# Will this change to a Trainium2 kernel pass its check?

The kernel runs 3 model parts in a row (glmedge, zamba, falcon3) on the 8 cores of one Trainium2 chip. It is written with Tile and Bass and kept as a source tree under src/, which a build step joins into one file. The check builds it, runs it in the instruction-level simulator with the race detector on, and compares the outputs with a reference. The source before the change passes.

## The change

~~~diff
--- a/src/common/sems.py
+++ b/src/common/sems.py
@@ -8,7 +8,7 @@
     oproj_pe oproj_dve oproj_act ss_pe ss_dve
     ffn_pe ffn_dve ffn_act down_pe down_dve down_act add_pe x2_dve x2_act
     zc_dve zc_act zp_pe zu_dve zn_dve dt_pe dt_dve dt_act run_pe run_dve run_tp run_act
-    cv_pe cv_act cv_dve lk_pe lk_act vd_pe vd_dve z_pe z_dve z_act
+    cv_pe cv_act cv_dve lk_pe lk_act vd_pe vd_dve z_pe zs_dve z_dve z_act
     fd_pe fd_act fd_dve mx_pe gt_dve gt_act zo_pe zo_dve zo_act za_pe x3_dve
     kt_pe kt_dve kt_act fx_dve fx_act fx_pool fx_pe x3_here fin_here
     out_pe out_act y_sent yo_done sent told
--- a/src/common/vectors.py
+++ b/src/common/vectors.py
@@ -14,7 +14,7 @@
         k.sp.dma_start(out=tile[:], in_=k.ins["glmedge_" + name].rearrange("(b p) i -> p b i", p=128)).then_inc(k.s.angles, 16)
 def load(k):
     t, ins = k.t, k.ins
-    put = lambda out, source: k.pool.dma_start(out=out, in_=source).then_inc(k.s.small, 16)
+    put = lambda out, source: k.sp.dma_start(out=out, in_=source).then_inc(k.s.small, 16)
     put(t.xown[:], ins["glmedge_x"].rearrange("(b p) d -> p b d", p=128)[:, :, bass.ds(k.pid * 256, 256)])
     for row, n, name in ((GM, 2, "glmedge_g_m"), (ZA, 2, "zamba_g_a"), (GO, 4, "zamba_g_o"), (FA, 2, "falcon3_g_a")):
         put(t.rows[row:row + n, :], ins[name].rearrange("(m p) -> m p", p=128))
--- a/src/falcon3/final.py
+++ b/src/falcon3/final.py
@@ -10,7 +10,7 @@
     a, b = (t.fsum[:, i, :].rearrange("p (h n i) -> p n h i", h=2, n=16) for i in range(2))
     k.dve.tensor_tensor(out=t.fy[:], in0=a, in1=b, op=OP.add).then_inc(s.fx_dve, 1)
     k.pe.wait_ge(s.fx_dve, 25)
-    k.pe.wait_ge(s.z_dve, 6)
+    k.pe.wait_ge(s.z_dve, 3)
     k.pe.wait_ge(s.fd_act, 12)
     for j, bank in enumerate(BANKS):
         ps = k.bank[bank].bitcast(BF16)
--- a/src/falcon3/loads.py
+++ b/src/falcon3/loads.py
@@ -1,4 +1,4 @@
-from src.common import exchange, stream
+from src.common import stream
 from src.falcon3 import plan
 def _cache(k, slots, name, free):
     out = []
@@ -8,7 +8,6 @@
         out.append((slot, free[i], [(to[:, a:a + 4, :], of[:, a:a + 4, :]) for a in (0, 4)]))
     return out
 def keys(k):
-    k.sp.wait_ge(k.s.recv[exchange.X2][2], 16)
     return _cache(k, plan.K, "k_past", (None, (k.s.down_pe, 12)))
 def loads(k):
     s, w = k.s, lambda name: k.ins["falcon3_" + name].rearrange("(k p) c -> p k c", p=128)
--- a/src/glmedge/down.py
+++ b/src/glmedge/down.py
@@ -1,15 +1,19 @@
 from src.common import exchange, norm, outputs, partial, stream, vectors
 from src.common.types import AF, OP
-from src.glmedge import plan
+from src.glmedge import ffn, plan
 def project(k, b, span):
     t, s = k.t, k.s
     if (b, span[0]) == (0, 0):
         for i in range(3):
             k.pe.wait_ge(s.full[plan.WD[i]], plan.FULL_WD[i])
-        k.pe.wait_ge(s.ffn_dve, 21)
+        k.pe.wait_ge(s.att_pt, 3)
+        k.pe.wait_ge(s.att_mix, 3)
+        k.pe.wait_ge(s.ss_dve, 2)
+    if span[0] == 0:
+        k.pe.wait_ge(s.ffn_dve, ffn.READY[b])
     weights = lambda j: stream.view(k, plan.WD[j // 2], 2, 2048)[:, j % 2, :]
     features = [t.hid[:, j, b * 128:(b + 1) * 128] for j in range(6)]
-    partial.groups(k, b, b, span, (0, 1, 2, 3), weights, features, (s.down_pe, s.down_act, s.down_dve))
+    partial.groups(k, b, b, span, (0, 1, 2), weights, features, (s.down_pe, s.down_act, s.down_dve))
     if span[-1] == 3:
         k.pool.wait_ge(s.down_act, 2 * b + 2)
         k.pool.wait_ge(s.down_dve, 2 * b + 2)
@@ -17,7 +21,7 @@
 def add(k, b):
     t, s, cols, ps = k.t, k.s, slice(b * 128, (b + 1) * 128), k.bank[6 + b % 2]
     k.pe.wait_ge(s.recv[exchange.PART][b], 16)
-    k.pe.wait_ge(s.ffn_dve, 17)
+    k.pe.wait_ge(s.ffn_dve, 17 if b else 14)
     if b == 2:
         k.pe.wait_ge(s.ss_dve, 4)
     partial.add(k, exchange.PART, b, ps[:, 0:256]).then_inc(s.add_pe, 1)
--- a/src/glmedge/ffn.py
+++ b/src/glmedge/ffn.py
@@ -1,12 +1,9 @@
 from src.common import exchange, matmul, norm, stream
 from src.common.types import AF, OP
 from src.glmedge import plan
-BLOCK_BANKS = (4, 6, 7)
-BANKS = {2: (0, 1), 3: (2, 3), 4: (4, 6), 5: (0, 1)}
-def _x(k, c, b):
-    return exchange.place(k, exchange.X1, b)[:, c // 2, c % 2 * 128:c % 2 * 128 + 128]
-def _weights(k, up, j):
-    return stream.area(k, plan.WGU[j // 3], 3, 2, 16, 384)[:, up, :, j % 3 * 128:j % 3 * 128 + 128]
+STEPS = ((0, 0), (1, 0), (0, 1), (1, 1), (2, 0), (2, 1))
+READY = (9, 12, 18)
+BANKS = ((4, 6), (7, 3))
 def statistics(k, b):
     k.act.preload_act_table_set(norm.TABLE)
     k.act.wait_ge(k.s.recv[exchange.X1][b], 16)
@@ -14,54 +11,35 @@
 def spread(k, b):
     k.pe.wait_ge(k.s.own_act, 2)
     norm.spread(k, 3 + b, 5, 3 * b + 9)
-def project_block(k, b):
-    s = k.s
-    if b == 0:
+def project(k, f):
+    s, (b, half) = k.s, STEPS[f]
+    if f in (0, 2):
         for up in range(2):
-            k.pe.wait_ge(s.full[plan.WGU[0] + up], 32)
+            k.pe.wait_ge(s.full[plan.WGU[half] + up], 32)
+    if f == 0:
         k.pe.wait_ge(s.att_act, 6)
-    k.pe.wait_ge(s.recv[exchange.X1][b], 16)
-    for up in range(2):
-        for j in range(2):
-            w = _weights(k, up, j)
-            pairs = [(w[:, c, :], _x(k, c, b)) for c in range(16)]
-            last = matmul.run(k, k.bank[BLOCK_BANKS[b]][:, (2 * up + j) * 128:(2 * up + j + 1) * 128], pairs)
-    last.then_inc(s.ffn_pe, 1)
-def project(k, j):
-    s = k.s
-    if j == 2:
-        k.pe.wait_ge(s.att_mix, 3)
-    elif j == 3:
+    elif f == 1:
         k.pe.wait_ge(s.ss_dve, 3)
     else:
-        k.pe.wait_ge(s.ffn_dve, {4: 5, 5: 11}[j])
+        k.pe.wait_ge(s.ffn_dve, 3 * f - 4)
+    k.pe.wait_ge(s.recv[exchange.X1][b], 16)
+    x, w = exchange.place(k, exchange.X1, b), stream.area(k, plan.WGU[half], 3, 2, 16, 384)
     for up in range(2):
-        if j == 3:
-            k.pe.wait_ge(s.full[plan.WGU[1] + up], 32)
-        w, ps = _weights(k, up, j), k.bank[BANKS[j][up]]
-        for b in range(3):
-            last = matmul.run(k, ps[:, b * 128:(b + 1) * 128], [(w[:, c, :], _x(k, c, b)) for c in range(16)])
+        for j in range(3):
+            pairs = [(w[:, up, c, j * 128:(j + 1) * 128], x[:, c // 2, c % 2 * 128:c % 2 * 128 + 128]) for c in range(16)]
+            last = matmul.run(k, k.bank[BANKS[f % 2][up]][:, j * 128:(j + 1) * 128], pairs)
         last.then_inc(s.ffn_pe, 1)
-def _finish(k, step, silu, gs, us, out):
-    k.act.wait_ge(k.s.ffn_dve, 3 * step + 1)
-    k.act.activation(silu, gs, AF.Silu).then_inc(k.s.ffn_act, 1)
-    k.dve.wait_ge(k.s.ffn_act, step + 1)
-    k.dve.wait_ge(k.s.ffn_dve, 3 * step + 2)
-    k.dve.tensor_tensor(out=out, in0=silu, in1=us, op=OP.mult).then_inc(k.s.ffn_dve, 1)
-def activate_block(k, b):
-    t, s, i, ps = k.t, k.s, b % 2, k.bank[BLOCK_BANKS[b]]
-    pair = lambda a: a.rearrange("p (j t) -> p j t", j=2)
-    bc = t.bc[:, 3 + b, :].unsqueeze(1).to_broadcast([128, 2, 128])
+def activate(k, f):
+    t, s, i, (b, half) = k.t, k.s, f % 2, STEPS[f]
+    three = lambda a: a.rearrange("p (j t) -> p j t", j=3)
+    bc = t.bc[:, 3 + b, :].unsqueeze(1).to_broadcast([128, 3, 128])
     k.dve.wait_ge(s.bc_act, 4 + b)
-    k.dve.wait_ge(s.ffn_pe, b + 1)
     for up, to in ((0, t.gs), (1, t.us)):
-        k.dve.tensor_tensor(out=pair(to[:, i, 0:256]), in0=pair(ps[:, up * 256:up * 256 + 256]), in1=bc, op=OP.mult).then_inc(s.ffn_dve, 1)
-    _finish(k, b, pair(t.silu[:, i, 0:256]), pair(t.gs[:, i, 0:256]), pair(t.us[:, i, 0:256]), t.hid[:, 0:2, b * 128:(b + 1) * 128])
-def activate(k, j):
-    t, s, i, step = k.t, k.s, (j + 1) % 2, j + 1
-    rows = t.bc[:, 3:6, :].rearrange("p b t -> p (b t)")
-    for up, to in ((0, t.gs), (1, t.us)):
-        k.dve.wait_ge(s.ffn_pe, 2 * j + up)
-        k.dve.tensor_tensor(out=to[:, i], in0=k.bank[BANKS[j][up]][:, 0:384], in1=rows, op=OP.mult).then_inc(s.ffn_dve, 1)
-    _finish(k, step, t.silu[:, i], t.gs[:, i], t.us[:, i], t.hid[:, j, :])
+        k.dve.wait_ge(s.ffn_pe, 2 * f + up + 1)
+        k.dve.tensor_tensor(out=three(to[:, i]), in0=three(k.bank[BANKS[i][up]][:, 0:384]), in1=bc, op=OP.mult).then_inc(s.ffn_dve, 1)
+    k.act.wait_ge(s.ffn_dve, 3 * f + 1)
+    k.act.activation(t.silu[:, i], t.gs[:, i], AF.Silu).then_inc(s.ffn_act, 1)
+    k.dve.wait_ge(s.ffn_act, f + 1)
+    k.dve.wait_ge(s.ffn_dve, 3 * f + 2)
+    k.dve.tensor_tensor(out=t.hid[:, 3 * half:3 * half + 3, b * 128:(b + 1) * 128], in0=three(t.silu[:, i]), in1=three(t.us[:, i]), op=OP.mult).then_inc(s.ffn_dve, 1)
 
--- a/src/glmedge/qkv.py
+++ b/src/glmedge/qkv.py
@@ -1,22 +1,23 @@
 from src.common import consts, matmul, stream
 from src.common.types import AF, OP
 from src.glmedge import plan
-def project(k, b, part):
+def project(k, b, i):
     t, s, ps = k.t, k.s, k.bank[2 + b % 2]
     kv, q = stream.view(k, plan.WKV, 2, 16, 128), stream.view(k, plan.WQ, 16, 256)
-    x = t.xg[:, :, b * 128:(b + 1) * 128]
-    if part == 0:
+    x, out = t.xg[:, :, b * 128:(b + 1) * 128], ps[:, i * 128:(i + 1) * 128]
+    if i == 0:
         if b == 0:
             k.pe.wait_ge(s.full[plan.WKV], 32)
-            k.pe.wait_ge(s.full[plan.WQ], 32)
         elif b == 2:
             k.pe.wait_ge(s.v_act, 1)
         k.pe.wait_ge(s.prep_dve, 4 * b + 4)
-        for i, w in enumerate((kv[:, 0], q[:, :, 0:128])):
-            matmul.run(k, ps[:, i * 128:(i + 1) * 128], [(w[:, c, :], x[:, c, :]) for c in range(16)])
+    elif (i, b) == (1, 0):
+        k.pe.wait_ge(s.full[plan.WQ], 32)
+    if i < 3:
+        w = kv[:, 0] if i == 0 else q[:, :, i * 128 - 128:i * 128]
+        matmul.run(k, out, [(w[:, c, :], x[:, c, :]) for c in range(16)])
         return
-    matmul.run(k, ps[:, 256:384], [(q[:, c, 128:256], x[:, c, :]) for c in range(16)])
-    matmul.run(k, ps[:, 384:512], [(x[:, c, :], kv[:, 1, c, :]) for c in range(16)]).then_inc(s.qkv_pe, 1)
+    matmul.run(k, out, [(x[:, c, :], kv[:, 1, c, :]) for c in range(16)]).then_inc(s.qkv_pe, 1)
     k.act.wait_ge(s.qkv_pe, b + 1)
     if b == 2:
         k.act.wait_ge(s.qkv_dve, 3)
--- a/src/schedule.py
+++ b/src/schedule.py
@@ -15,9 +15,10 @@
     for b in range(3):
         prep.fetch(k, b)
     vectors.angles(k)
-    for layer_loads in (loads.first, loads.early, vectors.steps, loads.late, zloads.early, floads.keys, floads.loads, floads.last):
+    stream.emit(k, loads.first(k))
+    vectors.load(k)
+    for layer_loads in (loads.early, vectors.steps, loads.late, zloads.early, zloads.last, floads.keys, floads.loads, floads.last):
         stream.emit(k, layer_loads(k))
-    vectors.load(k)
     k.act.preload_act_table_set(norm.TABLE)
     consts.emit(k)
     prep.gain(k)
@@ -31,30 +32,34 @@
     norm.spread(k, 0, 5, 6, 3)
     prep.scale_tables(k)
     prep.warm(k, 40)
-    qkv.project(k, 0, 0)
-    qkv.project(k, 0, 1)
+    for i in range(4):
+        qkv.project(k, 0, i)
     qkv.values(k, 0)
     qkv.project(k, 1, 0)
     qkv.rotate(k, 0)
     qkv.project(k, 1, 1)
-    qkv.values(k, 1)
+    qkv.project(k, 1, 2)
     attention.scores(k, 0)
     attention.exponents(k, 0)
     attention.divide(k, 0)
-    prep.own(k)
+    qkv.project(k, 1, 3)
+    qkv.values(k, 1)
     qkv.project(k, 2, 0)
     qkv.rotate(k, 1)
     attention.transpose(k, 0)
     qkv.project(k, 2, 1)
+    attention.mix(k, 0)
+    qkv.project(k, 2, 2)
     attention.scores(k, 1)
-    attention.mix(k, 0)
     attention.exponents(k, 1)
+    attention.divide(k, 1)
+    qkv.project(k, 2, 3)
+    qkv.values(k, 2)
+    attention.transpose(k, 1)
     qkv.rotate(k, 2)
-    qkv.values(k, 2)
-    attention.divide(k, 1)
+    attention.mix(k, 1)
+    prep.own(k)
     attention.scores(k, 2)
-    attention.transpose(k, 1)
-    attention.mix(k, 1)
     attention.exponents(k, 2)
     attention.divide(k, 2)
     oproj.project(k, 0)
@@ -62,56 +67,65 @@
     attention.mix(k, 2)
     oproj.residual(k, 0)
     oproj.project(k, 1)
+    oproj.hand_over(k, 0)
     oproj.residual(k, 1)
-    oproj.hand_over(k, 0)
     oproj.project(k, 2)
+    oproj.hand_over(k, 1)
     oproj.residual(k, 2)
-    oproj.hand_over(k, 1)
+    ffn.statistics(k, 0)
+    ffn.project(k, 0)
     oproj.hand_over(k, 2)
     oproj.tell(k)
-    ffn.statistics(k, 0)
-    ffn.project_block(k, 0)
     ffn.spread(k, 0)
-    ffn.activate_block(k, 0)
+    ffn.activate(k, 0)
     for b in (1, 2):
         ffn.statistics(k, b)
-        ffn.project_block(k, b)
+        ffn.project(k, b)
         ffn.spread(k, b)
-        ffn.activate_block(k, b)
-    for j in range(2, 6):
-        ffn.project(k, j)
-        ffn.activate(k, j)
+        ffn.activate(k, b)
+    ffn.project(k, 3)
+    ffn.activate(k, 3)
+    down.project(k, 0, FRONT + REAR)
+    ffn.project(k, 4)
+    ffn.activate(k, 4)
+    down.project(k, 1, FRONT)
+    down.add(k, 0)
+    down.project(k, 1, REAR)
+    ffn.project(k, 5)
+    down.hand_over(k, 0)
+    ffn.activate(k, 5)
     zprep.emit(k)
-    down.project(k, 0, FRONT + REAR)
-    down.project(k, 1, FRONT + REAR)
-    down.add(k, 0)
     down.project(k, 2, FRONT)
-    down.hand_over(k, 0)
+    down.add(k, 1)
     down.project(k, 2, REAR)
-    down.add(k, 1)
+    down.hand_over(k, 1)
 def zamba_front(k):
     project.statistics(k, 0)
-    project.project(k, 0, 0)
-    down.hand_over(k, 1)
-    project.project(k, 0, 1)
+    for part in range(2):
+        project.project(k, 0, part)
     dt.project(k, 0)
+    project.spread(k, 0)
+    project.scale(k, 0)
+    project.gate(k, 0, 0)
     down.add(k, 2)
     down.tell(k)
-    project.spread(k, 0)
-    project.scale(k, 0)
-    project.statistics(k, 1)
-    project.project(k, 1, 0)
+    project.gate(k, 0, 1)
     down.hand_over(k, 2)
     for b in range(2):
         down.store(k, b)
-    project.project(k, 1, 1)
+    project.statistics(k, 1)
+    for part in range(2):
+        project.project(k, 1, part)
     dt.project(k, 1)
     project.spread(k, 1)
     project.scale(k, 1)
     zprep.factors(k)
+    project.gate_scale(k, 0)
+    for part in range(2):
+        project.gate(k, 1, part)
     project.statistics(k, 2)
-    project.project(k, 2, 0)
-    project.project(k, 2, 1)
+    for part in range(2):
+        project.project(k, 2, part)
     dt.project(k, 2)
     dt.softplus(k)
     project.spread(k, 2)
@@ -124,8 +138,6 @@
     for i in range(4, 6):
         conv.convolve(k, i)
     link.products(k)
-    for part in range(2):
-        project.gate(k, 0, part)
     for r in range(3):
         link.values(k, r)
 def zamba_back(k):
@@ -134,7 +146,7 @@
         scan.fade(k, 0, g, 0)
         turn(g)
     project.gate_silu(k, 0)
-    project.gate(k, 1, 0)
+    project.gate_scale(k, 1)
     scan.mix(k, 0, 0)
     scan.mix(k, 0, 1)
     gate.emit(k, 0)
@@ -151,13 +163,13 @@
     turn(5, 6)
     scan.fade(k, 1, 1, 1)
     turn(7, 8)
-    project.gate(k, 1, 1)
+    project.gate(k, 2, 0)
     project.gate_silu(k, 1)
     scan.mix(k, 1, 0)
     scan.mix(k, 1, 1)
     gate.emit(k, 1)
-    for part in range(2):
-        project.gate(k, 2, part)
+    project.gate(k, 2, 1)
+    project.gate_scale(k, 2)
     project.gate_silu(k, 2)
     zoproj.add(k, 0)
     turn(9, 10)
--- a/src/zamba/dt.py
+++ b/src/zamba/dt.py
@@ -3,7 +3,7 @@
 def project(k, b):
     s = k.s
     if b == 0:
-        k.pe.wait_ge(s.ffn_dve, 16)
+        k.pe.wait_ge(s.ffn_dve, 17)
         k.pe.wait_ge(s.steps, 16)
     x = exchange.place(k, exchange.X2, b)
     pairs = [(x[:, c // 2, c % 2 * 128:c % 2 * 128 + 128], k.t.wdt[:, c, :]) for c in range(16)]
--- a/src/zamba/gate.py
+++ b/src/zamba/gate.py
@@ -12,7 +12,7 @@
     k.dve.wait_ge(s.gt_dve, 4 * b + 1)
     k.dve.tensor_tensor(out=t.ga[:], in0=k.bank[4][:], in1=t.skipv[:], op=OP.add).then_inc(s.gt_dve, 1)
     k.dve.wait_ge(s.gt_dve, 4 * b + 2)
-    k.dve.wait_ge(s.z_dve, 2 * b + 2)
+    k.dve.wait_ge(s.z_dve, b + 1)
     k.dve.wait_ge(s.gt_act, b)
     k.dve.tensor_tensor(out=t.gg[:], in0=t.ga[:], in1=t.sz[:, b % 2, :], op=OP.mult).then_inc(s.gt_dve, 1)
     k.dve.wait_ge(s.gt_dve, 4 * b + 3)
--- a/src/zamba/loads.py
+++ b/src/zamba/loads.py
@@ -1,5 +1,5 @@
 import concourse.bass as bass
-from src.common import stream
+from src.common import exchange, stream
 from src.zamba import plan
 def _halves(k, slots, of, free):
     out = []
@@ -12,11 +12,14 @@
     u, pair = k.ins["zamba_w_u"].rearrange("(k p) c -> p k c", p=128), k.pid // 2
     to = stream.view(k, plan.PG, 16, 128)
     out = [(plan.PG, (s.oproj_pe, 3), [(to[:, :, 64 * i:64 * i + 64], u[:, :, bass.ds(pair * 64 + c, 64)]) for i, c in enumerate((4096, 4352))])]
-    out += _halves(k, plan.V, u[:, :, bass.ds(k.pid * 512, 512)], ((s.qkv_pe, 3), (s.ffn_pe, 5)))
+    out += _halves(k, plan.V, u[:, :, bass.ds(k.pid * 512, 512)], ((s.qkv_pe, 3), (s.ffn_pe, 10)))
     out += _halves(k, plan.Z, k.ins["zamba_w_z"].rearrange("(k p) c -> p k c", p=128), (None, None))
-    of = k.ins["zamba_w_o"].rearrange("(j p) c -> p j c", p=128)
+    return out
+def last(k):
+    k.sp.wait_ge(k.s.recv[exchange.X2][2], 16)
+    of, out = k.ins["zamba_w_o"].rearrange("(j p) c -> p j c", p=128), []
     for i, slot in enumerate(plan.O):
         to = stream.view(k, slot, 2, 2048)
-        out.append((slot, (s.ffn_pe, 11), [(to[:, j], of[:, 2 * i + j]) for j in range(2)]))
+        out.append((slot, None, [(to[:, j], of[:, 2 * i + j]) for j in range(2)]))
     return out
 
--- a/src/zamba/plan.py
+++ b/src/zamba/plan.py
@@ -1,6 +1,7 @@
 from src.common.types import BF16, F32
 PLAN = [
-    ("diag", "scratch", 0, [128, 5, 4, 128], BF16), ("zs", "scratch", 0, [128, 512], F32), ("sz", "scratch", 2048, [128, 2, 512], BF16),
+    ("diag", "scratch", 0, [128, 5, 4, 128], BF16), ("sz", "scratch", 2048, [128, 2, 512], BF16),
+    ("zs", "gather", 20576, [128, 2, 512], BF16),
     ("skipv", "scratch", 4096, [128, 512], BF16),
     ("u", "scratch", 5120, [128, 5, 388], BF16), ("pz", "scratch", 5120, [128, 4, 512], BF16),
     ("uT", "scratch", 9216, [128, 4, 384], BF16), ("pg", "scratch", 12288, [64, 2, 384], BF16), ("link", "scratch", 13824, [128, 3, 384], BF16),
--- a/src/zamba/prep.py
+++ b/src/zamba/prep.py
@@ -4,7 +4,7 @@
 def emit(k):
     t, s = k.t, k.s
     made = lambda i: i.then_inc(s.zc_dve, 1)
-    k.dve.wait_ge(s.ffn_dve, 21)
+    k.dve.wait_ge(s.ffn_dve, 18)
     k.dve.wait_ge(s.own_act, 2)
     for b in range(5):
         for j in range(4):
--- a/src/zamba/project.py
+++ b/src/zamba/project.py
@@ -43,25 +43,30 @@
         if b == 0:
             for i in range(2):
                 k.pe.wait_ge(s.full[plan.Z[i]], plan.FULL_Z[i])
-            k.pe.wait_ge(s.cv_dve, 3)
-        else:
-            k.pe.wait_ge(s.z_dve, 2 * b - 1)
+        k.pe.wait_ge(s.x2_dve, 4)
+        k.pe.wait_ge(s.ss_dve, 5)
+        k.pe.wait_ge(s.zs_dve, b)
     for j in (2 * part, 2 * part + 1):
-        last = matmul.run(k, k.bank[0][:, j * 128:(j + 1) * 128], [(_weights(k, plan.Z, c, slice(j * 128, j * 128 + 128)), _x(k, c, b)) for c in range(16)])
+        last = matmul.run(k, k.bank[7][:, j * 128:(j + 1) * 128], [(_weights(k, plan.Z, c, slice(j * 128, j * 128 + 128)), _x(k, c, b)) for c in range(16)])
     if part:
         last.then_inc(s.z_pe, 1)
+def gate_scale(k, b):
+    t, s = k.t, k.s
+    k.dve.wait_ge(s.z_pe, b + 1)
+    k.dve.wait_ge(s.x2_dve, 9)
+    if b == 2:
+        k.dve.wait_ge(s.z_dve, 1)
+    k.dve.tensor_tensor(out=t.zs[:, b % 2, :].rearrange("p (j t) -> p j t", j=4), in0=k.bank[7].rearrange("p (j t) -> p j t", j=4),
+                        in1=t.bc[:, b, :].unsqueeze(1).to_broadcast([128, 4, 128]), op=OP.mult).then_inc(s.zs_dve, 1)
 def gate_silu(k, b):
     t, s = k.t, k.s
-    k.dve.wait_ge(s.z_pe, b + 1)
-    k.dve.wait_ge(s.z_dve, 2 * b)
+    k.act.wait_ge(s.zs_dve, b + 1)
+    k.act.wait_ge(s.cv_dve, 6)
+    k.act.wait_ge(s.z_dve, b)
+    k.act.activation(t.th[:], t.zs[:, b % 2, :], AF.Tanh, scale=0.5).then_inc(s.z_act, 1)
+    k.dve.wait_ge(s.z_act, b + 1)
     k.dve.wait_ge(s.cv_pe, 6)
-    k.dve.tensor_tensor(out=t.zs[:].rearrange("p (j t) -> p j t", j=4), in0=k.bank[0][:].rearrange("p (j t) -> p j t", j=4),
-                        in1=t.bc[:, b, :].unsqueeze(1).to_broadcast([128, 4, 128]), op=OP.mult).then_inc(s.z_dve, 1)
-    k.act.wait_ge(s.z_dve, 2 * b + 1)
-    k.act.wait_ge(s.cv_dve, 6)
-    k.act.activation(t.th[:], t.zs[:], AF.Tanh, scale=0.5).then_inc(s.z_act, 1)
-    k.dve.wait_ge(s.z_act, b + 1)
     if b == 2:
         k.dve.wait_ge(s.gt_dve, 3)
-    k.dve.scalar_tensor_tensor(out=t.sz[:, b % 2, :], in0=t.th[:], scalar=1.0, in1=t.zs[:], op0=OP.add, op1=OP.mult).then_inc(s.z_dve, 1)
+    k.dve.scalar_tensor_tensor(out=t.sz[:, b % 2, :], in0=t.th[:], scalar=1.0, in1=t.zs[:, b % 2, :], op0=OP.add, op1=OP.mult).then_inc(s.z_dve, 1)
 
~~~

## Review

The diff moves the tile zs from scratch to offset 20576 of gather, adds zs_dve, and sends the z projection to bank 7. Which tiles lie at which offsets of the scratch and gather areas, according to the plan lines?

~~~text
$ grep -rnE '"(gather|scratch)"|gather|\[128, [0-9, ]+\], (BF16|F32)\)' src
src/common/norm.py:4:    ("ss", "state", 13824, [128, 12], F32), ("rs", "state", 13888, [128, 12], F32), ("eight", "state", 13952, [128, 8], F32),
src/common/norm.py:5:    ("bc", "state", 9216, [128, 6, 128], F32),
src/common/norm.py:7:def gathered(k, n, parts, width, eps):
src/common/outputs.py:2:PLAN = [("nat", "state", 12288, [128, 3, 256], BF16)]
src/common/arena.py:16:    "const": (CONST, STATE), "state": (STATE, MESSAGE), "message": (MESSAGE, GATHER), "gather": (GATHER, WEIGHTS),
src/common/arena.py:17:    "weights": (WEIGHTS, KEYS), "keys": (KEYS, SCRATCH), "scratch": (SCRATCH, END),
src/common/arena.py:33:    psum = nc.alloc_psum_tensor("psum", [128, 8, 512], F32)
src/common/stream.py:6:    ("late", "gather", exchange.SPARE, [128, SLOT_BYTES // 2], BF16),
src/common/consts.py:3:    ("ident", "const", 0, [128, 128], BF16), ("identf", "const", 256, [128, 128], F32), ("tri", "const", 768, [128, 128], F32),
src/common/consts.py:4:    ("onesf", "const", 1280, [128, 128], F32), ("ones", "const", 1792, [128, 128], BF16), ("mask", "const", 2048, [128, 128], BF16),
src/common/consts.py:5:    ("maskT", "const", 2304, [128, 128], BF16), ("perm", "const", 2560, [128, 128], BF16), ("pick", "const", 2816, [128, 8, 128], BF16),
src/common/consts.py:6:    ("eps6", "const", 6112, [128, 1], F32), ("eps5", "const", 6144, [128, 1], F32),
src/common/util.py:4:from concourse.kernels.custom_comms.mesh import tile_mesh_allgather_device, tile_mesh_alltoall_device
src/common/util.py:43:    def gather(self, every, mine):
src/common/util.py:45:        tile_mesh_allgather_device(self.tc, every, mine, "R p c -> S p R c", replica_groups=GROUPS)
src/common/util.py:77:        self.gather(every[:], mine[:].rearrange("p b c -> p (b c)"))
src/common/vectors.py:4:    ("rows", "const", 4864, [32, 128], BF16), ("vec", "const", 5120, [128, 32], F32), ("heads", "const", 5248, [128, 3, 8], BF16),
src/common/vectors.py:5:    ("gain", "const", 5312, [128, 16], BF16), ("gainf", "const", 5344, [128, 16], F32), ("wdt", "const", 5408, [128, 16, 8], BF16),
src/common/vectors.py:6:    ("cosn", "const", 5664, [128, 3, 32], BF16), ("sinn", "const", 5856, [128, 3, 32], BF16), ("xown", "state", 12288, [128, 3, 256], BF16),
src/common/exchange.py:10:    ("g_mix", "gather", 0, [128, 3, 8, 256], BF16), ("g_x2", "gather", 0, [128, 3, 8, 258], BF16),
src/common/exchange.py:11:    ("g_x1", "gather", 12384, [128, 3, 8, 258], BF16), ("g_part", "gather", 24768, [128, 3, 8, 258], BF16),
src/common/exchange.py:12:    ("m_mix", "message", 0, [128, 3, 256], BF16), ("m_x1", "message", 1536, [128, 3, 258], BF16),
src/common/exchange.py:13:    ("m_x2", "message", 3104, [128, 3, 258], BF16), ("m_part", "message", 4672, [128, 2, 8, 258], BF16),
src/zamba/layer.py:53:        env.gather(xA[:], msg[:])
src/zamba/layer.py:136:        env.gather(gA[:], msg2[:])
src/zamba/project.py:28:    norm.gathered(k, 6 + b, exchange.sums(k, exchange.X2, b), 2048, k.t.eps5)
src/zamba/plan.py:3:    ("diag", "scratch", 0, [128, 5, 4, 128], BF16), ("zs", "scratch", 0, [128, 512], F32), ("sz", "scratch", 2048, [128, 2, 512], BF16),
src/zamba/plan.py:4:    ("skipv", "scratch", 4096, [128, 512], BF16),
src/zamba/plan.py:5:    ("u", "scratch", 5120, [128, 5, 388], BF16), ("pz", "scratch", 5120, [128, 4, 512], BF16),
src/zamba/plan.py:6:    ("uT", "scratch", 9216, [128, 4, 384], BF16), ("pg", "scratch", 12288, [64, 2, 384], BF16), ("link", "scratch", 13824, [128, 3, 384], BF16),
src/zamba/plan.py:7:    ("vd", "scratch", 16128, [128, 3, 512], BF16), ("ez", "scratch", 19200, [128, 2, 512], BF16),
src/zamba/plan.py:8:    ("ga", "state", 0, [128, 512], BF16), ("gg", "state", 1024, [128, 512], BF16), ("gq", "state", 2048, [128, 4, 128], BF16),
src/zamba/plan.py:9:    ("zy", "state", 3072, [128, 2, 128], F32), ("nrun", "state", 4096, [128, 384], BF16), ("th", "state", 4864, [128, 512], BF16),
src/zamba/plan.py:10:    ("dx", "state", 5888, [128, 3, 8], F32), ("dl", "state", 5984, [128, 3, 8], F32), ("dt", "state", 6080, [128, 3, 8], F32),
src/zamba/plan.py:11:    ("dh", "state", 6176, [128, 3, 8], F32), ("da", "state", 6272, [128, 3, 8], F32), ("dr", "state", 6368, [128, 3, 8], F32),
src/zamba/plan.py:12:    ("split", "state", 6464, [128, 2, 3, 24], BF16), ("ea", "state", 6752, [128, 8], F32), ("skip", "state", 6784, [128, 4], BF16),
src/zamba/plan.py:13:    ("go", "state", 6816, [128, 4], BF16), ("run", "state", 6848, [128, 384], BF16),
src/zamba/plan.py:14:    ("mg", "message", 0, [128, 2, 4, 128], BF16),
src/zamba/plan.py:15:    ("x3", "message", 12928, [128, 2, 384], BF16),
src/zamba/oproj.py:25:    norm.gathered(k, 9 + b, exchange.sums(k, exchange.ZPART, b), 4096, t.eps5)
(63 lines in all)
~~~

The printed lines place g_x1 at gather 12384, and the diff places zs at 20576, inside g_x1; the listing stopped at 40 of 63 lines, so glmedge, falcon3 and the value of SPARE remain unshown. Where does SPARE lie, and what sends into the g_x1 and g_x2 areas?

~~~text
$ cat -n src/common/exchange.py | sed -n '1,75p'
1	from src.common.types import BF16, F32, GROUPS, I32
2	MIX, X1, PART, X2, ZPART = range(5)
3	KIND = ("mix", "x1", "part", "x2", "zpart")
4	TO_EACH = (False, False, True, False, True)
5	WIDTH = (256, 258, 258, 258, 258)
6	BYTES = 3 * 3 * 8 * 258 * 2
7	SPARE = 12384
8	CREDITS = 2
9	PLAN = [
10	    ("g_mix", "gather", 0, [128, 3, 8, 256], BF16), ("g_x2", "gather", 0, [128, 3, 8, 258], BF16),
11	    ("g_x1", "gather", 12384, [128, 3, 8, 258], BF16), ("g_part", "gather", 24768, [128, 3, 8, 258], BF16),
12	    ("m_mix", "message", 0, [128, 3, 256], BF16), ("m_x1", "message", 1536, [128, 3, 258], BF16),
13	    ("m_x2", "message", 3104, [128, 3, 258], BF16), ("m_part", "message", 4672, [128, 2, 8, 258], BF16),
14	]
15	def place(k, kind, b):
16	    return (k.t.g_mix, k.t.g_x1, k.t.g_part, k.t.g_x2, k.t.g_part)[kind][:, b]
17	def sums(k, kind, b):
18	    return place(k, kind, b)[:, :, 256:258].bitcast(F32).rearrange("p r o -> p (r o)")
19	def send(k, kind, b, message, sent, first=False):
20	    to = place(k, kind, b)[:, :, 0:message.shape[-1]].bitcast(I32)
21	    way = dict(rearrange="R p S c -> S p R c") if TO_EACH[kind] else dict(repeat="R p c -> S p R c")
22	    k.pool.remote_dma_broadcast_einops(to, message.bitcast(I32), remote_sem=k.s.recv[kind][b], local_sem=sent, bir_kernel_barrier=GROUPS if first else None, **way)
23	def tell(k, c, kind):
24	    k.pool.remote_sem_update_broadcast(k.s.credit[c], k.s.told, release=[place(k, kind, b) for b in range(3)])
~~~

In which order does the old schedule.py emit the calls around the zamba gate, conv, link and scan steps?

~~~text
$ cat -n src/schedule.py | sed -n '88,167p'
88	    down.project(k, 2, FRONT)
89	    down.hand_over(k, 0)
90	    down.project(k, 2, REAR)
91	    down.add(k, 1)
92	def zamba_front(k):
93	    project.statistics(k, 0)
94	    project.project(k, 0, 0)
95	    down.hand_over(k, 1)
96	    project.project(k, 0, 1)
97	    dt.project(k, 0)
98	    down.add(k, 2)
99	    down.tell(k)
100	    project.spread(k, 0)
101	    project.scale(k, 0)
102	    project.statistics(k, 1)
103	    project.project(k, 1, 0)
104	    down.hand_over(k, 2)
105	    for b in range(2):
106	        down.store(k, b)
107	    project.project(k, 1, 1)
108	    dt.project(k, 1)
109	    project.spread(k, 1)
110	    project.scale(k, 1)
111	    zprep.factors(k)
112	    project.statistics(k, 2)
113	    project.project(k, 2, 0)
114	    project.project(k, 2, 1)
115	    dt.project(k, 2)
116	    dt.softplus(k)
117	    project.spread(k, 2)
118	    project.scale(k, 2)
119	    down.store(k, 2)
120	    dt.run(k)
121	    for i in range(4):
122	        conv.convolve(k, i)
123	    dt.turn(k)
124	    for i in range(4, 6):
125	        conv.convolve(k, i)
126	    link.products(k)
127	    for part in range(2):
128	        project.gate(k, 0, part)
129	    for r in range(3):
130	        link.values(k, r)
131	def zamba_back(k):
132	    turn = lambda *which: [keys.turn(k, i) for i in which]
133	    for g in range(2):
134	        scan.fade(k, 0, g, 0)
135	        turn(g)
136	    project.gate_silu(k, 0)
137	    project.gate(k, 1, 0)
138	    scan.mix(k, 0, 0)
139	    scan.mix(k, 0, 1)
140	    gate.emit(k, 0)
141	    scan.fade(k, 1, 0, 0)
142	    turn(2)
143	    scan.fade(k, 1, 0, 1)
144	    turn(3, 4)
145	    zoproj.project(k, 0, FRONT)
146	    gate.sums(k, 0)
147	    zoproj.project(k, 0, REAR)
148	    for b in range(3):
149	        outputs.arrived(k, 0, b)
150	    scan.fade(k, 1, 1, 0)
151	    turn(5, 6)
152	    scan.fade(k, 1, 1, 1)
153	    turn(7, 8)
154	    project.gate(k, 1, 1)
155	    project.gate_silu(k, 1)
156	    scan.mix(k, 1, 0)
157	    scan.mix(k, 1, 1)
158	    gate.emit(k, 1)
159	    for part in range(2):
160	        project.gate(k, 2, part)
161	    project.gate_silu(k, 2)
162	    zoproj.add(k, 0)
163	    turn(9, 10)
164	    tokens.emit(k)
165	    for r in range(3):
166	        scan.fade(k, 2, 0, r)
167	        turn(11 + r)
~~~

SPARE is 12384, so the tile late shares its start with g_x1, and exchange.py lines 19 to 24 show send and tell; schedule.py lines 127 to 161 show gate, gate_silu and gate.emit in one sequence. How long is a slot of stream.py?

~~~text
$ cat -n src/common/stream.py | sed -n '1,60p'
1	from src.common import exchange
2	from src.common.types import BF16
3	SLOTS, SLOT_BYTES, LATE = 12, 8192, 11
4	PLAN = [
5	    ("weights", "weights", 0, [128, LATE, SLOT_BYTES // 2], BF16),
6	    ("late", "gather", exchange.SPARE, [128, SLOT_BYTES // 2], BF16),
7	]
8	def view(k, slot, *dims):
9	    flat = k.t.weights[:, slot, :] if slot < LATE else k.t.late[:]
10	    n = 1
11	    for d in dims:
12	        n *= d
13	    names = " ".join(f"d{j}" for j in range(len(dims)))
14	    return flat[:, 0:n].rearrange(f"p ({names}) -> p {names}", **{f"d{j}": d for j, d in enumerate(dims)})
15	def area(k, slot, count, *dims):
16	    flat = k.t.weights[:, slot:slot + count, :].rearrange("p s c -> p (s c)")
17	    names = " ".join(f"d{j}" for j in range(len(dims)))
18	    return flat.rearrange(f"p ({names}) -> p {names}", **{f"d{j}": d for j, d in enumerate(dims)})
19	def emit(k, loads):
20	    for slot, free, parts in loads:
21	        if free is not None:
22	            k.sp.wait_ge(*free)
23	        assert len(parts) == 2
24	        for out, source in parts:
25	            k.sp.dma_start(out=out, in_=source).then_inc(k.s.full[slot], 16)
~~~

Following banks and counts named in the diff: where in src/zamba are x2_dve, cv_pe, cv_dve, z_act and the banks of the conv and link steps touched?

~~~text
$ grep -rnE 'k\.bank\[|^BANKS|x2_dve|cv_dve|cv_pe|z_act|zu_dve' src/zamba
src/zamba/link.py:4:    k.pe.wait_ge(s.cv_dve, 2)
src/zamba/link.py:5:    places = [k.bank[6][:, 0:384], k.bank[7][:, 0:256], k.bank[7][:, 256:384]]
src/zamba/link.py:12:    t, s, half = k.t, k.s, k.bank[1 + r][:].bitcast(BF16)
src/zamba/link.py:13:    k.pe.wait_ge(s.cv_dve, 6)
src/zamba/project.py:18:            k.pe.wait_ge(s.zu_dve, 2)
src/zamba/project.py:21:        matmul.run(k, k.bank[b % 2][:, j * 128:(j + 1) * 128], [(_weights(k, plan.V, c, slice(j * 128, j * 128 + 128)), _x(k, c, b)) for c in range(16)])
src/zamba/project.py:24:        matmul.run(k, k.bank[2 + b % 2][:, 0:128], [(w[:, c, :], _x(k, c, b)) for c in range(16)]).then_inc(s.zp_pe, 1)
src/zamba/project.py:38:    k.dve.tensor_tensor(out=t.u[:, 0:4, cols], in0=k.bank[b % 2][:].rearrange("p (j t) -> p j t", j=4), in1=t.bc[:, b, :].unsqueeze(1).to_broadcast([128, 4, 128]), op=OP.mult).then_inc(s.zu_dve, 1)
src/zamba/project.py:39:    k.dve.tensor_tensor(out=t.u[:, 4, cols], in0=k.bank[2 + b % 2][:, 0:128], in1=t.bc[:, b, :], op=OP.mult).then_inc(s.zu_dve, 1)
src/zamba/project.py:46:            k.pe.wait_ge(s.cv_dve, 3)
src/zamba/project.py:50:        last = matmul.run(k, k.bank[0][:, j * 128:(j + 1) * 128], [(_weights(k, plan.Z, c, slice(j * 128, j * 128 + 128)), _x(k, c, b)) for c in range(16)])
src/zamba/project.py:57:    k.dve.wait_ge(s.cv_pe, 6)
src/zamba/project.py:58:    k.dve.tensor_tensor(out=t.zs[:].rearrange("p (j t) -> p j t", j=4), in0=k.bank[0][:].rearrange("p (j t) -> p j t", j=4),
src/zamba/project.py:61:    k.act.wait_ge(s.cv_dve, 6)
src/zamba/project.py:62:    k.act.activation(t.th[:], t.zs[:], AF.Tanh, scale=0.5).then_inc(s.z_act, 1)
src/zamba/project.py:63:    k.dve.wait_ge(s.z_act, b + 1)
src/zamba/dt.py:10:    matmul.run(k, k.bank[4][:, 8 * b:8 * b + 8], pairs).then_inc(s.dt_pe, 1)
src/zamba/dt.py:16:        k.dve.scalar_tensor_tensor(out=t.dx[:, b, :], in0=k.bank[4][:, 8 * b:8 * b + 8], scalar=t.rs[:, 6 + b:7 + b], in1=t.heads[:, 0, :], op0=OP.mult, op1=OP.add).then_inc(s.dt_dve, 1)
src/zamba/dt.py:30:    t, s, ps = k.t, k.s, k.bank[4]
src/zamba/dt.py:48:    t, s, half = k.t, k.s, k.bank[4][:].bitcast(BF16)
src/zamba/gate.py:8:    k.dve.wait_ge(s.cv_pe, 6)
src/zamba/gate.py:13:    k.dve.tensor_tensor(out=t.ga[:], in0=k.bank[4][:], in1=t.skipv[:], op=OP.add).then_inc(s.gt_dve, 1)
src/zamba/gate.py:28:    s, ps = k.s, k.bank[5][:, 384 + b:385 + b]
src/zamba/conv.py:4:    k.pe.wait_ge(s.zu_dve, 6)
src/zamba/conv.py:8:        ps = k.bank[6 + i][0:64, 0:384]
src/zamba/conv.py:11:        ps = k.bank[i - 2][:, 0:384]
src/zamba/conv.py:15:    last.then_inc(s.cv_pe, 1)
src/zamba/conv.py:17:    k.act.wait_ge(s.cv_pe, i + 1)
src/zamba/conv.py:18:    k.act.wait_ge(s.cv_dve, i)
src/zamba/conv.py:23:    k.dve.scalar_tensor_tensor(out=out, in0=th, scalar=1.0, in1=ps, op0=OP.add, op1=OP.mult).then_inc(s.cv_dve, 1)
src/zamba/scan.py:10:    ps, cols, row = k.bank[2 + q % 2], slice(b * 128, b * 128 + 128), slice(r * 128, r * 128 + 128)
src/zamba/scan.py:31:        k.dve.wait_ge(s.cv_pe, 6)
src/zamba/scan.py:45:        out = k.bank[4][64 * (h % 2):64 * (h % 2) + 64, h // 2 * 128:h // 2 * 128 + 128]
src/zamba/prep.py:17:    k.dve.wait_ge(s.x2_dve, 7)
src/zamba/prep.py:25:    k.act.wait_ge(s.x2_dve, 7)
src/zamba/oproj.py:22:    t, s, cols, ps = k.t, k.s, slice(b * 128, (b + 1) * 128), k.bank[5]
src/zamba/oproj.py:39:    outputs.turn(k, 1, b, k.t.x3, k.bank[5][:])
~~~

A slot is 8192 bytes, so late ends at 12384 + 8192 = 20576, exactly where zs starts. The grep showed conv.py line 8 writing bank 6 + i and link.py line 5 using bank 7, the bank that the gate projection now takes. Which of those writes does conv.py make, and under which waits?

~~~text
$ cat -n src/zamba/conv.py | sed -n '1,30p'
1	from src.common.types import AF, OP
2	def convolve(k, i):
3	    t, s = k.t, k.s
4	    k.pe.wait_ge(s.zu_dve, 6)
5	    k.pe.wait_ge(s.ss_dve, 6)
6	    if i < 2:
7	        q = slice(64 * i, 64 * i + 64)
8	        ps = k.bank[6 + i][0:64, 0:384]
9	        steps = [(t.diag[q, 4, j, q], t.u[q, 4, 1 + j:385 + j]) for j in range(4)]
10	    else:
11	        ps = k.bank[i - 2][:, 0:384]
12	        steps = [(t.diag[:, i - 2, j, :], t.u[:, i - 2, 1 + j:385 + j]) for j in range(4)]
13	    for j, (lhsT, rhs) in enumerate(steps):
14	        last = k.pe.matmul(ps, lhsT, rhs, start=j == 0, stop=j == 3)
15	    last.then_inc(s.cv_pe, 1)
16	    th = t.th[0:ps.shape[0], 0:384]
17	    k.act.wait_ge(s.cv_pe, i + 1)
18	    k.act.wait_ge(s.cv_dve, i)
19	    k.act.activation(th, ps, AF.Tanh, scale=0.5).then_inc(s.cv_act, 1)
20	    k.dve.wait_ge(s.cv_act, i + 1)
21	    k.dve.wait_ge(s.ss_pe, 6)
22	    out = t.pg[:, i, :] if i < 2 else t.uT[:, i - 2, :]
23	    k.dve.scalar_tensor_tensor(out=out, in0=th, scalar=1.0, in1=ps, op0=OP.add, op1=OP.mult).then_inc(s.cv_dve, 1)
~~~

Line 5 of link.py takes bank 7 columns 0 to 383 as two of its places. Which engine writes and which reads them, after which waits, and does link.values put the vector engine behind that write before gate_scale for block 1?

~~~text
$ cat -n src/zamba/link.py | sed -n '1,30p'
1	from src.common.types import AF, BF16, OP
2	def products(k):
3	    t, s = k.t, k.s
4	    k.pe.wait_ge(s.cv_dve, 2)
5	    places = [k.bank[6][:, 0:384], k.bank[7][:, 0:256], k.bank[7][:, 256:384]]
6	    for r in range(3):
7	        k.pe.matmul(places[r], t.pg[:, 0, r * 128:(r + 1) * 128], t.pg[:, 1, r * 128:], start=True, stop=True).then_inc(s.lk_pe, 1)
8	    for r in range(3):
9	        k.act.wait_ge(s.lk_pe, (1, 3, 3)[r])
10	        k.act.activation(t.link[:, r, r * 128:], places[r], AF.Copy, scale=0.25).then_inc(s.lk_act, 1)
11	def values(k, r):
12	    t, s, half = k.t, k.s, k.bank[1 + r][:].bitcast(BF16)
13	    k.pe.wait_ge(s.cv_dve, 6)
14	    for b in range(4):
15	        last = k.pe.transpose(half[:, b * 128:(b + 1) * 128], t.uT[:, b, r * 128:(r + 1) * 128], t.ident[:])
16	    last.then_inc(s.vd_pe, 1)
17	    k.dve.wait_ge(s.vd_pe, r + 1)
18	    k.dve.wait_ge(s.dt_dve, 6)
19	    k.dve.tensor_tensor(out=t.vd[:, r, :].rearrange("p (h e) -> p h e", e=64), in0=half[:, 0:512].rearrange("p (h e) -> p h e", e=64),
20	                        in1=t.dh[:, r, :].unsqueeze(2).to_broadcast([128, 8, 64]), op=OP.mult).then_inc(s.vd_dve, 1)
~~~

gate now waits for x2_dve 4 and ss_dve 5, and gate_scale waits for x2_dve 9, all from the diff. Who increments x2_dve, ss_dve and x2_act in glmedge and elsewhere, and can the counts be reached by what stands ahead in the order?

~~~text
$ grep -rnE 'x2_dve|ss_dve|x2_act|add_pe|s\.late|ss_pe' src
src/schedule.py:18:    for layer_loads in (loads.first, loads.early, vectors.steps, loads.late, zloads.early, floads.keys, floads.loads, floads.last):
src/common/norm.py:31:        ins.then_inc(k.s.ss_pe, 1)
src/common/norm.py:33:    k.dve.wait_ge(k.s.ss_pe, count)
src/common/norm.py:34:    k.dve.tensor_copy(message.bitcast(F32), ps).then_inc(k.s.ss_dve, 1)
src/common/sems.py:8:    oproj_pe oproj_dve oproj_act ss_pe ss_dve
src/common/sems.py:9:    ffn_pe ffn_dve ffn_act down_pe down_dve down_act add_pe x2_dve x2_act
src/zamba/gate.py:25:    k.act.wait_ge(s.ss_pe, 6 + b)
src/zamba/gate.py:39:    k.dve.wait_ge(s.ss_pe, 7 + b)
src/zamba/gate.py:41:    k.dve.tensor_copy(k.t.m_part[:, (3 + b) % 2, :, 256:258].bitcast(F32), ps.unsqueeze(1).to_broadcast([128, 8, 1])).then_inc(s.ss_dve, 1)
src/zamba/conv.py:5:    k.pe.wait_ge(s.ss_dve, 6)
src/zamba/conv.py:21:    k.dve.wait_ge(s.ss_pe, 6)
src/zamba/prep.py:17:    k.dve.wait_ge(s.x2_dve, 7)
src/zamba/prep.py:25:    k.act.wait_ge(s.x2_dve, 7)
src/zamba/oproj.py:19:    k.pool.wait_ge(s.ss_dve, 7 + b)
src/zamba/oproj.py:27:    k.pe.wait_ge(s.ss_dve, 7 + b)
src/zamba/oproj.py:38:    k.pe.wait_ge(k.s.ss_dve, (8, 8, 9)[b])
src/glmedge/down.py:22:        k.pe.wait_ge(s.ss_dve, 4)
src/glmedge/down.py:23:    partial.add(k, exchange.PART, b, ps[:, 0:256]).then_inc(s.add_pe, 1)
src/glmedge/down.py:24:    k.dve.wait_ge(s.add_pe, b + 1)
src/glmedge/down.py:25:    k.dve.tensor_tensor(out=t.x2[:, :, cols], in0=ps[:, 0:256].rearrange("p (m t) -> p m t", m=2), in1=t.x1[:, :, cols], op=OP.add).then_inc(s.x2_dve, 1)
src/glmedge/down.py:26:    k.dve.wait_ge(s.x2_dve, 3 * b + 1)
src/glmedge/down.py:28:        k.dve.tensor_scalar(out=t.m_x2[:, b, m * 128:(m + 1) * 128], in0=t.x2[:, m, cols], scalar1=t.vec[:, vectors.ZA + m:vectors.ZA + m + 1], scalar2=None, op0=OP.mult).then_inc(s.x2_dve, 1)
src/glmedge/down.py:29:    k.act.wait_ge(s.x2_dve, 3 * b + 1)
src/glmedge/down.py:30:    k.act.wait_ge(s.ss_pe, (2, 3, 4)[b])
src/glmedge/down.py:31:    k.act.activation(t.sq[:, b % 2], t.x2[:, :, cols], AF.Square).then_inc(s.x2_act, 1)
src/glmedge/down.py:34:    k.pe.wait_ge(s.x2_act, b + 1)
src/glmedge/down.py:39:    k.pool.wait_ge(s.ss_dve, 4 + b)
src/glmedge/down.py:40:    k.pool.wait_ge(s.x2_dve, 3 * b + 3)
src/glmedge/down.py:45:    k.pe.wait_ge(k.s.x2_dve, 3 * b + 1)
src/glmedge/down.py:49:    k.pool.wait_ge(k.s.add_pe, 3)
src/glmedge/ffn.py:35:        k.pe.wait_ge(s.ss_dve, 3)
src/glmedge/oproj.py:14:        k.pe.wait_ge(s.ss_dve, 1)
src/glmedge/oproj.py:31:        k.act.wait_ge(s.ss_pe, 1)
src/glmedge/oproj.py:38:    k.pool.wait_ge(s.ss_dve, b + 1)
~~~

conv.py lines 8 and 14 write bank 7 on the tensor engine, link.py lines 5 to 7 overwrite its columns 0 to 383, and neither waits for zs_dve; line 17 holds the vector engine behind that. down.py lines 25 and 28 raise x2_dve, and line 40 waits for 3 * b + 3 of it, which is 9 for block 2. Which other steps use banks 6 or 7?

~~~text
$ grep -rnE 'k\.bank\[[^0-5]|BANKS? *=|bank = |def turn|outputs\.turn' src
src/common/norm.py:18:    t, s, ps = k.t, k.s, k.bank[bank][:, first:first + 128 * count]
src/common/partial.py:7:        ps, before = k.bank[banks[i % len(banks)]], i - len(banks)
src/common/outputs.py:5:def turn(k, i, b, own, ps):
src/common/vectors.py:33:def turn(k, half):
src/common/kernel.py:10:        self.psum, self.bank = arena.banks(tc.nc)
src/zamba/link.py:5:    places = [k.bank[6][:, 0:384], k.bank[7][:, 0:256], k.bank[7][:, 256:384]]
src/zamba/project.py:21:        matmul.run(k, k.bank[b % 2][:, j * 128:(j + 1) * 128], [(_weights(k, plan.V, c, slice(j * 128, j * 128 + 128)), _x(k, c, b)) for c in range(16)])
src/zamba/project.py:38:    k.dve.tensor_tensor(out=t.u[:, 0:4, cols], in0=k.bank[b % 2][:].rearrange("p (j t) -> p j t", j=4), in1=t.bc[:, b, :].unsqueeze(1).to_broadcast([128, 4, 128]), op=OP.mult).then_inc(s.zu_dve, 1)
src/zamba/dt.py:47:def turn(k):
src/zamba/conv.py:8:        ps = k.bank[6 + i][0:64, 0:384]
src/zamba/conv.py:11:        ps = k.bank[i - 2][:, 0:384]
src/zamba/oproj.py:39:    outputs.turn(k, 1, b, k.t.x3, k.bank[5][:])
src/glmedge/down.py:18:    t, s, cols, ps = k.t, k.s, slice(b * 128, (b + 1) * 128), k.bank[6 + b % 2]
src/glmedge/down.py:33:    s, ps = k.s, k.bank[6 + b % 2]
src/glmedge/down.py:46:    outputs.turn(k, 0, b, k.t.x2, k.bank[5][:])
src/glmedge/attention.py:11:        ps, u = k.bank[6 + h], 2 * b + h
src/glmedge/attention.py:24:        k.act.activation(t.p[:, u, :n], k.bank[6 + u % 2][:, :n], AF.Exp, bias=t.stat[:, 1, u:u + 1], scale=plan.SCALE, accum_out=t.stat[:, 2, u:u + 1]).then_inc(s.att_act, 1)
src/glmedge/ffn.py:4:BLOCK_BANKS = (4, 6, 7)
src/glmedge/ffn.py:5:BANKS = {2: (0, 1), 3: (2, 3), 4: (4, 6), 5: (0, 1)}
src/glmedge/ffn.py:28:            last = matmul.run(k, k.bank[BLOCK_BANKS[b]][:, (2 * up + j) * 128:(2 * up + j + 1) * 128], pairs)
src/glmedge/ffn.py:41:        w, ps = _weights(k, up, j), k.bank[BANKS[j][up]]
src/glmedge/ffn.py:52:    t, s, i, ps = k.t, k.s, b % 2, k.bank[BLOCK_BANKS[b]]
src/glmedge/ffn.py:65:        k.dve.tensor_tensor(out=to[:, i], in0=k.bank[BANKS[j][up]][:, 0:384], in1=rows, op=OP.mult).then_inc(s.ffn_dve, 1)
src/glmedge/prep.py:24:        n, half = 4 * b + g, k.bank[g % 2][:].bitcast(BF16)
src/glmedge/prep.py:48:        k.pe.matmul(k.bank[7][:, 0:128], k.t.ones[:], k.t.ones[:], start=True, stop=True)
src/glmedge/prep.py:49:def turn_tables(k):
src/glmedge/prep.py:53:        half = k.bank[bank][:].bitcast(BF16)
src/falcon3/final.py:2:BANKS = (0, 1, 2, 3)
src/falcon3/final.py:16:        ps = k.bank[bank].bitcast(BF16)
src/falcon3/attend.py:26:def turn(k):
src/falcon3/keys.py:4:def turn(k, b):
~~~

Which bank and count does the square sum of block 1 use, and does store place a transpose into bank 7 after gate has written block 0 there?

~~~text
$ cat -n src/glmedge/down.py | sed -n '17,52p'
17	def add(k, b):
18	    t, s, cols, ps = k.t, k.s, slice(b * 128, (b + 1) * 128), k.bank[6 + b % 2]
19	    k.pe.wait_ge(s.recv[exchange.PART][b], 16)
20	    k.pe.wait_ge(s.ffn_dve, 17)
21	    if b == 2:
22	        k.pe.wait_ge(s.ss_dve, 4)
23	    partial.add(k, exchange.PART, b, ps[:, 0:256]).then_inc(s.add_pe, 1)
24	    k.dve.wait_ge(s.add_pe, b + 1)
25	    k.dve.tensor_tensor(out=t.x2[:, :, cols], in0=ps[:, 0:256].rearrange("p (m t) -> p m t", m=2), in1=t.x1[:, :, cols], op=OP.add).then_inc(s.x2_dve, 1)
26	    k.dve.wait_ge(s.x2_dve, 3 * b + 1)
27	    for m in range(2):
28	        k.dve.tensor_scalar(out=t.m_x2[:, b, m * 128:(m + 1) * 128], in0=t.x2[:, m, cols], scalar1=t.vec[:, vectors.ZA + m:vectors.ZA + m + 1], scalar2=None, op0=OP.mult).then_inc(s.x2_dve, 1)
29	    k.act.wait_ge(s.x2_dve, 3 * b + 1)
30	    k.act.wait_ge(s.ss_pe, (2, 3, 4)[b])
31	    k.act.activation(t.sq[:, b % 2], t.x2[:, :, cols], AF.Square).then_inc(s.x2_act, 1)
32	def hand_over(k, b):
33	    s, ps = k.s, k.bank[6 + b % 2]
34	    k.pe.wait_ge(s.x2_act, b + 1)
35	    norm.partial(k, k.t.sq[:, b % 2], ps[:, 256:257])
36	    norm.attach(k, 4 + b, ps[:, 256:257], k.t.m_x2[:, b, 256:])
37	    if b == 0:
38	        k.pool.wait_ge(s.credit[0], 16)
39	    k.pool.wait_ge(s.ss_dve, 4 + b)
40	    k.pool.wait_ge(s.x2_dve, 3 * b + 3)
41	    exchange.send(k, exchange.X2, b, k.t.m_x2[:, b, :], s.sent)
42	def store(k, b):
43	    k.pe.wait_ge(k.s.bc_act, (7, 7, 9)[b])
44	    k.pe.wait_ge(k.s.out_act, b)
45	    k.pe.wait_ge(k.s.x2_dve, 3 * b + 1)
46	    outputs.turn(k, 0, b, k.t.x2, k.bank[5][:])
47	    outputs.send(k, 0, b)
48	def tell(k):
49	    k.pool.wait_ge(k.s.add_pe, 3)
50	    exchange.tell(k, 1, exchange.PART)
~~~

down.py line 18 keeps block 1 in bank 7, line 36 raises ss_dve through attach, line 39 waits for 5 there, and line 46 stores through bank 5. Bank 7 after link is read by the scalar engine at link.py line 10: does scan.py put an lk_act wait on the tensor engine before gate writes block 2?

~~~text
$ cat -n src/zamba/scan.py | sed -n '1,55p'
1	from src.common import consts
2	from src.common.types import AF, OP
3	def tile(b, g, r):
4	    return (b + 1) * (b + g) + r
5	def group_of(q):
6	    b = 0 if q < 2 else 1 if q < 6 else 2
7	    return 2 * b + (q - b * (b + 1)) // (b + 1)
8	def fade(k, b, g, r):
9	    t, s, q = k.t, k.s, tile(b, g, r)
10	    ps, cols, row = k.bank[2 + q % 2], slice(b * 128, b * 128 + 128), slice(r * 128, r * 128 + 128)
11	    if q == 0:
12	        k.pe.wait_ge(s.run_act, 2)
13	        k.pe.wait_ge(s.const_pool, consts.PICK)
14	    if q < 2:
15	        k.pe.wait_ge(s.vd_dve, 2 + q)
16	    else:
17	        k.pe.wait_ge(s.fd_act, q - 1)
18	    for i in range(4):
19	        pick, out = t.pick[:, 4 * g + i, :], ps[:, i * 128:(i + 1) * 128]
20	        k.pe.matmul(out, pick, t.run[:, cols], start=True, stop=False)
21	        last = k.pe.matmul(out, t.nrun[:, row], pick, start=False, stop=r < b)
22	        if r == b:
23	            last = k.pe.matmul(out, t.ident[:], t.maskT[:], start=False, stop=True)
24	    last.then_inc(s.fd_pe, 1)
25	    k.act.wait_ge(s.fd_pe, q + 1)
26	    k.act.wait_ge(s.fd_dve, max(q - 1, 0))
27	    k.act.activation(t.ez[:, q % 2, :], ps[:], AF.Exp).then_inc(s.fd_act, 1)
28	    k.dve.wait_ge(s.fd_act, q + 1)
29	    k.dve.wait_ge(s.lk_act, 3)
30	    if q < 4:
31	        k.dve.wait_ge(s.cv_pe, 6)
32	    else:
33	        k.dve.wait_ge(s.mx_pe, group_of(q - 4) + 1)
34	    k.dve.tensor_tensor(out=t.pz[:, q % 4, :].rearrange("p (i t) -> p i t", i=4), in0=t.ez[:, q % 2, :].rearrange("p (i t) -> p i t", i=4),
35	                        in1=t.link[:, r, cols].unsqueeze(1).to_broadcast([128, 4, 128]), op=OP.mult).then_inc(s.fd_dve, 1)
36	def mix(k, b, g):
37	    t, s = k.t, k.s
38	    if g == 0:
39	        k.pe.wait_ge(s.vd_dve, 3)
40	        if b > 0:
41	            k.pe.wait_ge(s.gt_dve, 4 * b - 2)
42	    k.pe.wait_ge(s.fd_dve, tile(b, g, b) + 1)
43	    for i in range(4):
44	        h = 4 * g + i
45	        out = k.bank[4][64 * (h % 2):64 * (h % 2) + 64, h // 2 * 128:h // 2 * 128 + 128]
46	        for r in range(b + 1):
47	            last = k.pe.matmul(out, t.vd[:, r, h * 64:(h + 1) * 64], t.pz[:, tile(b, g, r) % 4, i * 128:(i + 1) * 128], start=r == 0, stop=r == b)
48	    last.then_inc(s.mx_pe, 1)
~~~

Besides zamba, the listing shows variable banks in attention.py, prep.py, ffn.py and down.py of glmedge, in falcon3/final.py and in norm.py and partial.py of common, and falcon3/keys.py holds the turn that runs between fade and gate. Which banks does keys.turn write, and does any of them meet bank 7 while the z projection waits there?

~~~text
$ cat -n src/falcon3/keys.py | sed -n '1,30p'
1	from src.common import stream
2	from src.common.types import BF16
3	from src.falcon3 import plan
4	def turn(k, b):
5	    t, s, i = k.t, k.s, b // 8
6	    half = k.bank[1][:].bitcast(BF16)
7	    if b == 0:
8	        k.pe.wait_ge(s.vd_dve, 1)
9	    if b % 8 == 0:
10	        k.pe.wait_ge(s.full[plan.K[i]], plan.FULL_K[i])
11	    if b > 0:
12	        k.pe.wait_ge((s.kt_act, s.kt_dve)[b % 2], (b + 1) // 2)
13	    cache = stream.view(k, plan.K[i], 8, 2, 256)[:, b % 8]
14	    for c in range(2):
15	        for h in range(2):
16	            last = k.pe.transpose(half[:, (2 * c + h) * 128:(2 * c + h + 1) * 128], cache[:, h, c * 128:(c + 1) * 128], t.ident[:])
17	    last.then_inc(s.kt_pe, 1)
18	    out, of = t.kT[:, b, :, 0:256], half[:, 0:512].rearrange("p (c s) -> p c s", c=2)
19	    if b % 2 == 0:
20	        k.dve.wait_ge(s.kt_pe, b + 1)
21	        k.dve.tensor_copy(out, of).then_inc(s.kt_dve, 1)
22	    else:
23	        k.act.wait_ge(s.kt_pe, b + 1)
24	        k.act.copy(out, of).then_inc(s.kt_act, 1)
~~~

keys.py line 6 writes bank 1, not bank 7, and scan.py line 29 puts an lk_act 3 wait on the vector engine before the fade count that mix needs, so link's bank 7 reads are over before gate writes block 2. What remains is the loss of block 1 in bank 7. Does the check report differing outputs, or stop at the open points of slots and banks first?

## Verdict

1. The change moves the z projection from bank 0 to bank 7 and splits off gate_scale. 2. Before, gate(1) came after conv and link, and bank 0 stayed its own until gate_silu(1). 3. Now both parts of gate(1) are emitted in zamba_front after gate_scale(0), before convolve, while gate_scale(1) comes in zamba_back after gate_silu(0). 4. Between them convolve(1) writes bank 7 partitions 0 to 63 (conv.py 8 and 14), then link.products overwrites columns 0 to 383 (link.py 5 to 7). Neither waits for zs_dve, and a wait for zs_dve 2 could not be met there. gate_scale(1) therefore scales link products as z for three of four column groups of block 1. 5. This is ordered, not a race: conv.py 20 and link.py 17 hold the vector engine behind these writes, and link's scalar reads end by scan.py 29, before fd_dve and mix. 6. zs at 20576 touches g_x1 but starts where late ends (12384 + 8192); the g_x1 readers are in ffn, likely finished by then. 7. x2_dve 4 and ss_dve 5 come from add(1) and hand_over(1), x2_dve 9 from add(2), all emitted earlier, so no cycle shows. store uses bank 5, keys.turn bank 1. 8. Open: the slots of V and O, vectors.load on the SP queue, and attention's reads of bank 6 before ffn; weighed as likely sound. The lost block 1 weighs most: wrong values.

Forecast: wrong values.

## The check

~~~text
tile_stack_glmedge_zamba_falcon3.py: 40 modules, 1542 lines
Relative error of output 0 in the simulator: 4.443e-03
Relative error of output 1 in the simulator: 4.379e-01
Relative error of output 2 in the simulator: 7.848e-03
E   AssertionError: relative error 4.378630e-01 > 2e-2 in output 1
E   assert 0.43786295881585535 < 0.02
1 failed
~~~

## Finding the cause

The check ended with output 1 off by 4.379e-01 while outputs 0 and 2 stayed below 8e-03, which agrees with the loss of z in bank 7. How do the lines of gate stand in the changed project.py, and do they wait for the scalar reads of link's bank 7?

~~~text
$ cat -n src/zamba/project.py | sed -n '30,73p'
30	    if b > 0:
31	        k.pe.wait_ge(k.s.out_act, 2)
32	    norm.spread(k, 6 + b, 5, 18 + 3 * b)
33	def scale(k, b):
34	    t, s, cols = k.t, k.s, slice(4 + b * 128, 132 + b * 128)
35	    k.dve.wait_ge(s.zc_dve, 21)
36	    k.dve.wait_ge(s.bc_act, 7 + b)
37	    k.dve.wait_ge(s.zp_pe, b + 1)
38	    k.dve.tensor_tensor(out=t.u[:, 0:4, cols], in0=k.bank[b % 2][:].rearrange("p (j t) -> p j t", j=4), in1=t.bc[:, b, :].unsqueeze(1).to_broadcast([128, 4, 128]), op=OP.mult).then_inc(s.zu_dve, 1)
39	    k.dve.tensor_tensor(out=t.u[:, 4, cols], in0=k.bank[2 + b % 2][:, 0:128], in1=t.bc[:, b, :], op=OP.mult).then_inc(s.zu_dve, 1)
40	def gate(k, b, part):
41	    s = k.s
42	    if part == 0:
43	        if b == 0:
44	            for i in range(2):
45	                k.pe.wait_ge(s.full[plan.Z[i]], plan.FULL_Z[i])
46	        k.pe.wait_ge(s.x2_dve, 4)
47	        k.pe.wait_ge(s.ss_dve, 5)
48	        k.pe.wait_ge(s.zs_dve, b)
49	    for j in (2 * part, 2 * part + 1):
50	        last = matmul.run(k, k.bank[7][:, j * 128:(j + 1) * 128], [(_weights(k, plan.Z, c, slice(j * 128, j * 128 + 128)), _x(k, c, b)) for c in range(16)])
51	    if part:
52	        last.then_inc(s.z_pe, 1)
53	def gate_scale(k, b):
54	    t, s = k.t, k.s
55	    k.dve.wait_ge(s.z_pe, b + 1)
56	    k.dve.wait_ge(s.x2_dve, 9)
57	    if b == 2:
58	        k.dve.wait_ge(s.z_dve, 1)
59	    k.dve.tensor_tensor(out=t.zs[:, b % 2, :].rearrange("p (j t) -> p j t", j=4), in0=k.bank[7].rearrange("p (j t) -> p j t", j=4),
60	                        in1=t.bc[:, b, :].unsqueeze(1).to_broadcast([128, 4, 128]), op=OP.mult).then_inc(s.zs_dve, 1)
61	def gate_silu(k, b):
62	    t, s = k.t, k.s
63	    k.act.wait_ge(s.zs_dve, b + 1)
64	    k.act.wait_ge(s.cv_dve, 6)
65	    k.act.wait_ge(s.z_dve, b)
66	    k.act.activation(t.th[:], t.zs[:, b % 2, :], AF.Tanh, scale=0.5).then_inc(s.z_act, 1)
67	    k.dve.wait_ge(s.z_act, b + 1)
68	    k.dve.wait_ge(s.cv_pe, 6)
69	    if b == 2:
70	        k.dve.wait_ge(s.gt_dve, 3)
71	    k.dve.scalar_tensor_tensor(out=t.sz[:, b % 2, :], in0=t.th[:], scalar=1.0, in1=t.zs[:, b % 2, :], op0=OP.add, op1=OP.mult).then_inc(s.z_dve, 1)
~~~

In the changed schedule.py, which steps stand between gate of block 1, link.products and gate_scale of block 1?

~~~text
$ cat -n src/schedule.py | sed -n '102,176p'
102	def zamba_front(k):
103	    project.statistics(k, 0)
104	    for part in range(2):
105	        project.project(k, 0, part)
106	    dt.project(k, 0)
107	    project.spread(k, 0)
108	    project.scale(k, 0)
109	    project.gate(k, 0, 0)
110	    down.add(k, 2)
111	    down.tell(k)
112	    project.gate(k, 0, 1)
113	    down.hand_over(k, 2)
114	    for b in range(2):
115	        down.store(k, b)
116	    project.statistics(k, 1)
117	    for part in range(2):
118	        project.project(k, 1, part)
119	    dt.project(k, 1)
120	    project.spread(k, 1)
121	    project.scale(k, 1)
122	    zprep.factors(k)
123	    project.gate_scale(k, 0)
124	    for part in range(2):
125	        project.gate(k, 1, part)
126	    project.statistics(k, 2)
127	    for part in range(2):
128	        project.project(k, 2, part)
129	    dt.project(k, 2)
130	    dt.softplus(k)
131	    project.spread(k, 2)
132	    project.scale(k, 2)
133	    down.store(k, 2)
134	    dt.run(k)
135	    for i in range(4):
136	        conv.convolve(k, i)
137	    dt.turn(k)
138	    for i in range(4, 6):
139	        conv.convolve(k, i)
140	    link.products(k)
141	    for r in range(3):
142	        link.values(k, r)
143	def zamba_back(k):
144	    turn = lambda *which: [keys.turn(k, i) for i in which]
145	    for g in range(2):
146	        scan.fade(k, 0, g, 0)
147	        turn(g)
148	    project.gate_silu(k, 0)
149	    project.gate_scale(k, 1)
150	    scan.mix(k, 0, 0)
151	    scan.mix(k, 0, 1)
152	    gate.emit(k, 0)
153	    scan.fade(k, 1, 0, 0)
154	    turn(2)
155	    scan.fade(k, 1, 0, 1)
156	    turn(3, 4)
157	    zoproj.project(k, 0, FRONT)
158	    gate.sums(k, 0)
159	    zoproj.project(k, 0, REAR)
160	    for b in range(3):
161	        outputs.arrived(k, 0, b)
162	    scan.fade(k, 1, 1, 0)
163	    turn(5, 6)
164	    scan.fade(k, 1, 1, 1)
165	    turn(7, 8)
166	    project.gate(k, 2, 0)
167	    project.gate_silu(k, 1)
168	    scan.mix(k, 1, 0)
169	    scan.mix(k, 1, 1)
170	    gate.emit(k, 1)
171	    project.gate(k, 2, 1)
172	    project.gate_scale(k, 2)
173	    project.gate_silu(k, 2)
174	    zoproj.add(k, 0)
175	    turn(9, 10)
176	    tokens.emit(k)
~~~

Lines 42 to 60 of project.py show no wait on what link leaves in bank 7, and schedule.py lines 124 and 149 enclose the conv and link writes at 135 to 140. zs has two halves, so block 1 can be scaled before conv. Does output 1 come within the tolerance with that order?

The check names output 1, with relative error 4.379e-01. project.gate of block 1 (schedule.py lines 124 and 125) leaves z in bank 7, but project.gate_scale of block 1 reads it at line 149. Between them convolve(1) at line 136 writes bank 7, partitions 0 to 63 (conv.py lines 8 and 14), and link.products at line 140 writes its columns 0 to 383. The vector engine is held behind both in emission order, so block 1 takes link products for z. The change set this off by naming bank 7 in gate (project.py line 50) and moving gate of block 1 ahead of conv without its gate_scale. The cure scales block 1 into the second half of zs before conv and makes convolve(1) wait for zs_dve 2 before it writes bank 7.

~~~diff
--- a/src/schedule.py
+++ b/src/schedule.py
@@ -130,6 +130,7 @@
     dt.softplus(k)
     project.spread(k, 2)
     project.scale(k, 2)
+    project.gate_scale(k, 1)
     down.store(k, 2)
     dt.run(k)
     for i in range(4):
@@ -146,7 +147,6 @@
         scan.fade(k, 0, g, 0)
         turn(g)
     project.gate_silu(k, 0)
-    project.gate_scale(k, 1)
     scan.mix(k, 0, 0)
     scan.mix(k, 0, 1)
     gate.emit(k, 0)
--- a/src/zamba/conv.py
+++ b/src/zamba/conv.py
@@ -3,6 +3,8 @@
     t, s = k.t, k.s
     k.pe.wait_ge(s.zu_dve, 6)
     k.pe.wait_ge(s.ss_dve, 6)
+    if i == 1:
+        k.pe.wait_ge(s.zs_dve, 2)
     if i < 2:
         q = slice(64 * i, 64 * i + 64)
         ps = k.bank[6 + i][0:64, 0:384]
~~~

The check should pass: output 1 should fall to an error of the order of outputs 0 and 2, below 2e-2, with no deadlock, since z_pe 2 and x2_dve 9 are both emitted before the moved gate_scale, and no race is likely in bank 7.

~~~text
tile_stack_glmedge_zamba_falcon3.py: 40 modules, 1544 lines
Relative error of output 0 in the simulator: 4.443e-03
Relative error of output 1 in the simulator: 6.790e-03
Relative error of output 2 in the simulator: 7.848e-03
1 passed
~~~

The fix was run again with one part left out at a time (lines of the changed kernel):
- src/schedule.py:133: needed; without it: E   concourse.bass_interp.DeadlockException: Deadlock detected!
- src/schedule.py:149: needed; without it: E   concourse.bass_interp.WorkerRaceCondition: Worker process crashed during simulation: 1 (exit code 1), 2 (exit code 1), 3 (exit code 1), 4 (exit code 1), 5 (exit code 1), 6 (exit code 1), 7 (exit c
- src/zamba/conv.py:6: needed; without it: E   concourse.bass_interp.WorkerRaceCondition: Worker process crashed during simulation: 1 (exit code 1), 3 (exit code 1), 4 (exit code 1), 5 (exit code 1), 6 (exit code 1), 7 (exit code 1)

## Why

The change failed through an overwritten value in bank 7. project.gate of block 1 left z there (changed schedule.py, lines 124 and 125), while project.gate_scale of block 1 read it at line 149. Between them convolve(1) wrote partitions 0 to 63 of bank 7, and link.products wrote its columns 0 to 383. Output 1 had a relative error of 4.379e-01. With gate_scale of block 1 moved before the convolutions and a wait for zs_dve 2 in convolve(1), it fell to 6.790e-03; the runs do not separate the conv overwrite from the link overwrite. In the source before the change and in the version that passed, no conv or link write to z's bank was emitted between a block's gate and its scaling read; in the version that failed, both were for block 1.

Read before the verdict: src/common/exchange.py:1-75, src/schedule.py:88-167, src/common/stream.py:1-60, src/zamba/conv.py:1-30, src/zamba/link.py:1-30, src/glmedge/down.py:17-52, src/zamba/scan.py:1-55, src/falcon3/keys.py:1-30.
